# Will this change to a Trainium2 kernel pass its check?

The kernel runs 3 model parts in a row (vitl, musicgen, llama1b) on the 8 cores of one Trainium2 chip. It is written with Tile and Bass and kept as a source tree under src/, which a build step joins into one file. The check builds it, runs it in the instruction-level simulator with the race detector on, and compares the outputs with a reference. The source before the change passes.

## The change

~~~diff
--- a/src/common/arena.py
+++ b/src/common/arena.py
@@ -2,7 +2,7 @@
 KB = 1024
 WEIGHTS = 112 * KB
 CONSTS = WEIGHTS
-STATE = CONSTS + 7 * KB
+STATE = CONSTS + 8 * KB
 END = 206 * KB
 BANKS = 8
 class Arena:
--- a/src/common/attend.py
+++ b/src/common/attend.py
@@ -59,8 +59,8 @@
     nc.tensor.wait_ge(s.dve, n.dve + 8)
     for b in range(NT):
         fold(1, b)
-    for h in range(2):
-        weigh(h).then_inc(s.pe, 1)
+    weigh(0)
+    weigh(1).then_inc(s.pe, 1)
     def maxima(h, i):
         w = 128 * (i + 1) if causal else T
         nc.vector.wait_ge(s.pe, n.pe + 3 * h + i + 1)
@@ -75,11 +75,7 @@
     maxima(1, 1)
     maxima(1, 2)
     topT_out(1)
-    for h in range(2):
-        H = slice(64 * h, 64 * h + 64)
-        nc.vector.wait_ge(s.pe, n.pe + 16 + h)
-        nc.vector.reciprocal(sb["rec"][H, :], k.ps[H, 6, :T]).then_inc(s.dve, 1)
-    nc.vector.wait_ge(s.dve, n.dve + 10)
+    nc.vector.wait_ge(s.act, n.act + 9)
     nc.vector.tensor_tensor(by_token(sb["mixT"][:]), natural(k.ps[:, 5, :T]), natural(sb["rec"][:]), ALU.mult).then_inc(s.dve, 1)
     nc.scalar.wait_ge(s.pe, n.pe + 7)
     nc.scalar.copy(v[:], narrow(k, 7)[:, 0:T].rearrange("p (i e) -> p i e", i=NT)).then_inc(s.act, 1)
@@ -87,5 +83,9 @@
         for b in range(NT):
             nc.scalar.wait_ge(s.pe, n.pe + 9 + 4 * h + b)
             nc.scalar.activation(p[:, h, b, lo(b) :], k.ps[:, KEYED[h][b], lo(b) : T], ACT.Exp, scale=SCALE).then_inc(s.act, 1)
-    return n._replace(pe=n.pe + 17, act=n.act + 7, dve=n.dve + 11)
+    nc.scalar.wait_ge(s.pe, n.pe + 16)
+    nc.scalar.activation(sb["rec"][:], k.ps[:, 6, :T], ACT.Ln).then_inc(s.act, 1)
+    nc.scalar.wait_ge(s.act, n.act + 8)
+    nc.scalar.activation(sb["rec"][:], sb["rec"][:], ACT.Exp, scale=-1.0).then_inc(s.act, 1)
+    return n._replace(pe=n.pe + 16, act=n.act + 9, dve=n.dve + 9)
 
--- a/src/common/consts.py
+++ b/src/common/consts.py
@@ -5,7 +5,7 @@
 TABLE, _END = arena.stack(arena.CONSTS, [
     ("ident", [128, 128], BF), ("mask_qk", [128, 128], BF), ("mask_kq", [128, 128], BF), ("ones", [128, 64], BF),
     ("picks", [128, NT, 64], BF), ("half2", [2, 2, 64], BF), ("sel8", [8, 4, 2, 64], BF), ("minus3", [3, 3, 128], BF),
-    ("minus8", [8, 8, 128], BF), ("pick16", [128, 32], BF), ("odd", [128, 2, 32], BF), ("neghalf", [128, 1], FP)])
+    ("minus8", [8, 8, 128], BF), ("pick16", [128, 32], BF), ("odd", [128, 2, 32], BF), ("neghalf", [128, 1], FP), ("zeros", [128, 512], BF)])
 assert _END <= arena.STATE
 def diagonal(nc, t, pattern, value):
     nc.gpsimd.affine_select(t, t, pattern, ALU.not_equal, value, base=0, channel_multiplier=1)
@@ -26,13 +26,14 @@
         t = g.affine_select(c[name][:], c[name][:], [[-q, 128]], ALU.is_ge, NEG, base=0, channel_multiplier=q)
     t.then_inc(s.gp, 1)
     v = nc.vector
+    v.memset(c["zeros"][:], 0.0).then_inc(s.dve, 1)
     v.memset(c["ones"][:], 1.0)
     for name in ("mixall0", "mixall1"):
         v.memset(c[name][:, 384:], 0.0)
     for name in ("picks", "pick16", "odd", "own"):
         t = v.memset(c[name][:], 0.0)
     t.then_inc(s.dve, 1)
-    v.wait_ge(s.dve, n.dve + 1)
+    v.wait_ge(s.dve, n.dve + 2)
     v.wait_ge(s.gp, n.gp + 2)
     with nc.allow_low_precision("sums of one 1 and zeros"):
         for i in range(NT):
@@ -42,5 +43,5 @@
         src = c["ident"][:, 64 * h : 64 * h + 32].rearrange("p (i j o) -> p i j o", i=2, o=2)[:, :, :, 1]
         t = v.tensor_copy(c["odd"][:, h, :16].rearrange("p (i j) -> p i j", j=8), src)
     t.then_inc(s.dve, 1)
-    return n._replace(gp=n.gp + 3, dve=n.dve + 2)
+    return n._replace(gp=n.gp + 3, dve=n.dve + 3)
 
--- a/src/common/mlp.py
+++ b/src/common/mlp.py
@@ -1,10 +1,11 @@
-from src.common import exchange
+from src.common import exchange, warm
 from src.common.norm_rows import PIECE_TILES
 from src.common.sems import AG_SLOTS, RING, RS_SLOTS
 from src.common.shapes import D, HALF, NT, T, by_token, natural
 DOWN = (7, 1, 2, 3, 4, 5)
 def up(k, n, w, first, parts, piece, leave):
     nc, sb, s = k.nc, k.sb, k.s
+    warm.idle(k, 14)
     nc.tensor.wait_ge(s.dve, n.dve)
     for a in range(2):
         slot = (piece + a) % AG_SLOTS
@@ -45,6 +46,8 @@
         if piece + i >= RS_SLOTS:
             nc.gpsimd.wait_ge(s.rs_free, 16 * ((piece + i) // RS_SLOTS))
         exchange.scatter(k, sb[f"rs{slot}"][:], sb["part"][:, i, :], s.rs[slot], "R (S j) c -> S (R j) c")
+    nc.tensor.wait_ge(s.dve, n.dve + 1)
+    warm.idle(k, 12)
     return n._replace(pe=n.pe + 6, act=n.act + 3, dve=n.dve + 3, tx=n.tx + 3)
 def collect(k, n, piece, tell):
     nc, sb, s = k.nc, k.sb, k.s
--- a/src/common/norm_rows.py
+++ b/src/common/norm_rows.py
@@ -1,3 +1,4 @@
+from src.common import warm
 from src.common.shapes import ALU, HALF, OWN
 PIECE_TILES = ((0, 1, 4, 5), (2, 3, 6, 7))
 def run(k, n, src, ready, eps, gain, shift, mine):
@@ -13,18 +14,20 @@
     v.wait_ge(s.dve, n.dve + 2)
     v.bn_aggr(mv[low, 0:2], st[low, :]).then_inc(s.dve, 1)
     v.wait_ge(s.dve, n.dve + 3)
-    v.tensor_scalar(mv[low, 2:3], mv[low, 1:2], eps, None, ALU.add)
     v.tensor_copy(mv[up, 0:1], mv[low, 0:1]).then_inc(s.dve, 1)
     v.wait_ge(s.dve, n.dve + 4)
     v.scalar_tensor_tensor(hg[:], src, mv[:, 0:1], gain, ALU.subtract, ALU.mult).then_inc(s.dve, 1)
-    v.wait_ge(s.gp, n.gp + 1)
+    v.wait_ge(s.gp, n.gp + 2)
     v.tensor_copy(mv[up, 3:4], mv[low, 3:4]).then_inc(s.dve, 1)
     v.wait_ge(s.dve, n.dve + 6)
     v.tensor_scalar(scale[:], sb["ident"][:], mv[:, 3:4], None, ALU.mult).then_inc(s.dve, 1)
-    nc.gpsimd.wait_ge(s.dve, n.dve + 4)
+    nc.gpsimd.wait_ge(s.dve, n.dve + 3)
+    nc.gpsimd.tensor_scalar(mv[low, 2:3], mv[low, 1:2], eps, None, ALU.add).then_inc(s.gp, 1)
+    nc.gpsimd.wait_ge(s.gp, n.gp + 1)
     nc.gpsimd.tensor_tensor(mv[low, 3:4], mv[low, 2:3], sb["neghalf"][low, :], ALU.pow).then_inc(s.gp, 1)
     for a in range(2):
         nc.tensor.matmul(k.ps[:, 1 + a, 0:256], lhsT=shift, rhs=sb["sel8"][:, 2 * a : 2 * a + 2, :, :].rearrange("q k n l -> q (k n l)"), start=True, stop=False)
+    warm.idle(k, 9)
     nc.tensor.wait_ge(s.dve, n.dve + 7)
     for a in range(2):
         for b in range(2):
@@ -38,7 +41,7 @@
     nc.scalar.copy(*out(0)).then_inc(s.act, 1)
     v.wait_ge(s.pe, n.pe + 2)
     v.tensor_copy(*out(1)).then_inc(s.dve, 1)
-    return n._replace(pe=n.pe + 2, act=n.act + 1, dve=n.dve + 8, gp=n.gp + 1)
+    return n._replace(pe=n.pe + 2, act=n.act + 1, dve=n.dve + 8, gp=n.gp + 2)
 def keep(k, n, src):
     nc, sb, s = k.nc, k.sb, k.s
     nc.scalar.copy(sb["hi"][:], src).then_inc(s.act, 1)
--- a/src/common/stream.py
+++ b/src/common/stream.py
@@ -4,6 +4,9 @@
     n: int
     dst: Any
     src: Any
+def check(loads):
+    assert [x.n for x in loads] == list(range(len(loads)))
+    return loads
 def issue(k, loads, after=()):
     for sem, value in after:
         k.nc.sync.wait_ge(sem, value)
--- /dev/null
+++ b/src/common/warm.py
@@ -0,0 +1,6 @@
+BANK = 7
+def idle(k, products, bank=BANK):
+    z = k.sb["zeros"]
+    for _ in range(products):
+        k.nc.tensor.matmul(k.ps[:, bank, :], lhsT=z[:, 0:128], rhs=z[:], start=True, stop=True)
+
--- a/src/llama1b/norm.py
+++ b/src/llama1b/norm.py
@@ -1,4 +1,4 @@
-from src.common import exchange
+from src.common import exchange, warm
 from src.common.shapes import ALU
 from src.llama1b import config as cfg
 def gain(k, n):
@@ -30,6 +30,7 @@
     v.tensor_copy(mv[up, 3:4], mv[low, 3:4]).then_inc(s.dve, 1)
     v.wait_ge(s.dve, n.dve + 6)
     v.tensor_scalar(sb["scale"][:, 0:32].rearrange("p (h t) -> p h t", h=2), sb["odd"][:, :, :16], mv[:, 3:4], None, ALU.mult).then_inc(s.dve, 1)
+    warm.idle(k, 10)
     nc.tensor.wait_ge(s.dve, n.dve + 7)
     for q in range(4):
         t = nc.tensor.matmul(k.ps[:, 1, 32 * q : 32 * q + 32], lhsT=y1[:, 128 * q : 128 * q + 128], rhs=sb["scale"][:, 0:32], start=True, stop=True)
--- a/src/llama1b/plan.py
+++ b/src/llama1b/plan.py
@@ -12,8 +12,9 @@
 assert BACK_END <= plan.TABLE["rec"][2]
 GAIN, END = arena.stack(plan.LAYERS + 21 * KB, [("gv", [16, 128], BF), ("gcol", [128, 16], FP)])
 TABLE = WEIGHTS | FRONT | BACK | GAIN
-def loads(k, name, at, src):
-    return parts(at, k.sb[name][:], tiles(k.io[src]), 4)
+def loads(k):
+    rows = ((cfg.GATE, "l_wgate", "gate"), (cfg.UP, "l_wup", "up"), (cfg.DOWN, "l_wdn", "down"))
+    return [x for at, name, c in rows for x in parts(at, k.sb[name][:], tiles(k.io["llama1b_w_" + c]), 4)]
 def vectors(k):
     return [(k.sb["gv"][:], k.io["llama1b_g_m"].rearrange("(k p) -> k p", p=128))]
 
--- a/src/musicgen/attention.py
+++ b/src/musicgen/attention.py
@@ -1,9 +1,10 @@
-from src.common import attend, exchange, qkv
+from src.common import attend, exchange, qkv, warm
 from src.common.gather import arrivals, tile
 from src.common.norm_rows import PIECE_TILES
 from src.musicgen import config as cfg
 def run(k, n):
     s, sb = k.s, k.sb
+    warm.idle(k, 14)
     n = qkv.run(k, n, ("m_wq", "m_wk", "m_wv"), cfg.WQ, lambda kk: tile(k, cfg.GATHER_IN, kk), PIECE_TILES[0] + PIECE_TILES[1], arrivals(k, cfg.GATHER_IN))
     n = attend.run(k, n, causal=True)
     k.nc.gpsimd.wait_ge(s.dve, n.dve)
--- a/src/musicgen/cross.py
+++ b/src/musicgen/cross.py
@@ -58,10 +58,12 @@
                 nc.tensor.matmul(k.ps[H, 3, 48 * r : 48 * r + 48], lhsT=kv[:, r, 1, H], rhs=cp[:, r, h, :], start=True, stop=True)
             t = nc.tensor.matmul(k.ps[H, 4, 192 * b : 192 * b + 192].rearrange("p (r l) -> p r l", r=4), lhsT=sb["ones"][:], rhs=cp[:, 4 * b : 4 * b + 4, h, :], start=True, stop=True)
     t.then_inc(s.pe, 1)
-    nc.vector.wait_ge(s.pe, n.pe + 6)
-    flat = lambda t: t[:].rearrange("p r l -> p (r l)")
-    nc.vector.reciprocal(flat(sb["crec"]), k.ps[:, 4, 0:384]).then_inc(s.dve, 1)
-    nc.vector.wait_ge(s.dve, n.dve + 4)
-    nc.vector.tensor_tensor(sb["cmix"][:, 0:384], k.ps[:, 3, 0:384], flat(sb["crec"]), ALU.mult).then_inc(s.dve, 1)
-    return n._replace(pe=n.pe + 6, act=n.act + 2, dve=n.dve + 5)
+    flat = sb["crec"][:].rearrange("p r l -> p (r l)")
+    nc.scalar.wait_ge(s.pe, n.pe + 6)
+    nc.scalar.activation(flat, k.ps[:, 4, 0:384], ACT.Ln).then_inc(s.act, 1)
+    nc.scalar.wait_ge(s.act, n.act + 3)
+    nc.scalar.activation(flat, flat, ACT.Exp, scale=-1.0).then_inc(s.act, 1)
+    nc.vector.wait_ge(s.act, n.act + 4)
+    nc.vector.tensor_tensor(sb["cmix"][:, 0:384], k.ps[:, 3, 0:384], flat, ALU.mult).then_inc(s.dve, 1)
+    return n._replace(pe=n.pe + 6, act=n.act + 4, dve=n.dve + 4)
 
--- a/src/musicgen/mlp.py
+++ b/src/musicgen/mlp.py
@@ -3,9 +3,12 @@
 from src.musicgen import config as cfg
 def run(k, n):
     nc, s, sb = k.nc, k.s, k.sb
+    nc.scalar.preload_act_table(ACT.Gelu_apprx_tanh)
     def leave(m):
         nc.scalar.wait_ge(s.pe, n.pe + m + 1)
         nc.scalar.activation(sb["hid"][:, m, :], k.ps[:, 3 + m, :T], ACT.Gelu_apprx_tanh).then_inc(s.act, 1)
     n = mlp.up(k, n, "m_wup", cfg.WUP, 2, cfg.GATHER_MLP, leave)._replace(act=n.act + 4)
-    return mlp.down(k, n, "m_wdn", cfg.WDN, 2, cfg.REDUCE, (s.act, n.act), piece_in=cfg.GATHER_MLP, tell=False)
+    n = mlp.down(k, n, "m_wdn", cfg.WDN, 2, cfg.REDUCE, (s.act, n.act), piece_in=cfg.GATHER_MLP, tell=False)
+    nc.scalar.preload_act_table(ACT.Silu)
+    return n
 
--- a/src/musicgen/plan.py
+++ b/src/musicgen/plan.py
@@ -20,16 +20,11 @@
     sb, io = k.sb, k.io
     return [Load(cfg.MEM, sb["mem"][:], io["musicgen_mem"]),
             Load(cfg.WCK, sb["m_wck"][:], tiles(io["musicgen_w_ck"])), Load(cfg.WCV, sb["m_wcv"][:], tiles(io["musicgen_w_cv"]))]
-def loads_attention(k):
+def loads(k):
     sb, io = k.sb, k.io
+    two = lambda at, c: parts(at, sb["m_w" + c][:], tiles(io["musicgen_w_" + {"up": "up", "dn": "down"}.get(c, c)]), 2)
     out = [Load(cfg.WQ + j, sb["m_w" + c][:], tiles(io["musicgen_w_" + c])) for j, c in enumerate("qkv")]
-    return out + parts(cfg.WO, sb["m_wo"][:], tiles(io["musicgen_w_o"]), 2)
-def loads_cross(k):
-    sb, io = k.sb, k.io
-    return [x for at, c in ((cfg.WCQ, "cq"), (cfg.WCO, "co")) for x in parts(at, sb["m_w" + c][:], tiles(io["musicgen_w_" + c]), 2)]
-def loads_mlp(k):
-    sb, io = k.sb, k.io
-    return parts(cfg.WUP, sb["m_wup"][:], tiles(io["musicgen_w_up"]), 2) + parts(cfg.WDN, sb["m_wdn"][:], tiles(io["musicgen_w_down"]), 2)
+    return out + two(cfg.WO, "o") + two(cfg.WCQ, "cq") + two(cfg.WCO, "co") + two(cfg.WUP, "up") + two(cfg.WDN, "dn")
 def vectors(k):
     io, sb, out = k.io, k.sb, []
     for i, c in enumerate("acm"):
--- a/src/schedule.py
+++ b/src/schedule.py
@@ -1,68 +1,78 @@
 from concourse import bass
-from src.common import consts, exchange, outputs, stream
+from src.common import consts, exchange, outputs, stream, warm
 from src.common.section import close, section
 from src.common.shapes import HALF, J, NT
 from src.llama1b import config as l_cfg, down as l_down, gate_up as l_gate_up, norm as l_norm, plan as l_plan
 from src.musicgen import attention as m_attention, config as m_cfg, cross as m_cross, mlp as m_mlp, norm_in as m_norm
 from src.musicgen import out as m_out, plan as m_plan, project as m_project, project_cross as m_project_cross, source as m_source
 from src.vitl import attention as v_attention, config as v_cfg, mlp as v_mlp, norm_in as v_norm, out as v_out, plan as v_plan, project as v_project
+EXP_LN = "natural_log_exp_and_others"
 def own_rows(k):
     pid = k.nc.scalar.partition_id()
     x, own = k.io["vitl_x"], k.sb["own"]
     return [(own[64 * h + J * i : 64 * h + J * i + J, :], x[bass.ds(pid * J + 128 * i, J), HALF * h : HALF * h + HALF]) for i in range(NT) for h in range(2)]
-def vitl(k, n):
+def loads(k):
+    return stream.check(v_plan.loads_front(k) + m_plan.loads_source(k) + v_plan.loads_mlp(k) + m_plan.loads(k) + l_plan.loads(k))
+def vitl(k, n, w):
     nc, s = k.nc, k.s
     with section(k, "vitl", s.done[0]):
-        stream.issue(k, v_plan.loads_in(k))
+        nc.scalar.preload_act_table_set(EXP_LN)
+        stream.issue(k, w[0:8])
         stream.vectors(k, nc.scalar, v_cfg.VEC_IN, v_plan.vectors_in(k))
         n = consts.build(k, n)
-        nc.scalar.wait_ge(s.dve, 1)
+        nc.scalar.wait_ge(s.dve, 2)
         stream.vectors(k, nc.scalar, v_cfg.VEC_OWN, own_rows(k))
         stream.vectors(k, nc.scalar, v_cfg.VEC_MID, v_plan.vectors_mid(k))
+        nc.tensor.wait_ge(s.dve, 1)
+        warm.idle(k, 24)
         n = v_norm.run(k, n)
         nc.gpsimd.wait_ge(s.pe, n.pe)
         exchange.tell(k, s.entered, release=[k.sb["x"][:], k.sb["xn"][:]])
         n = n._replace(tx=1)
-        stream.issue(k, m_plan.loads_source(k), after=[(s.pe, n.pe)])
-        stream.issue(k, v_plan.loads_mlp(k))
+        stream.issue(k, w[8:15], after=[(s.pe, n.pe)])
+        n = v_attention.run(k, n)
+        n = m_source.run(k, n)
+        warm.idle(k, 8)
+        stream.issue(k, w[15:19], after=[(s.mix[0], 16)])
         stream.vectors(k, nc.sync, m_cfg.VEC, m_plan.vectors(k))
-        n = v_attention.run(k, n)
-        stream.issue(k, m_plan.loads_attention(k))
-        n = m_source.run(k, n)
         n = v_project.run(k, n)
-        stream.issue(k, m_plan.loads_cross(k))
+        stream.issue(k, w[19:21], after=[(s.ag[1], 16)])
         n = v_mlp.run(k, n)
-        stream.issue(k, m_plan.loads_mlp(k))
+        stream.issue(k, w[21:22], after=[(s.rs[2], 16)])
         n = v_out.run(k, n)
         close(k, n)
     return n
-def musicgen(k, n):
+def musicgen(k, n, w):
     nc, s = k.nc, k.s
     with section(k, "musicgen", s.done[1], [(s.stored[0], "y0all")]):
         n = m_norm.run(k, n)
         n = outputs.send(k, n, "y0", "y0all", s.rows[0])
-        stream.issue(k, l_plan.loads(k, "l_wgate", l_cfg.GATE, "llama1b_w_gate"))
+        stream.issue(k, w[22:28], after=[(s.ag[3], 16)])
         n = m_attention.run(k, n)
+        warm.idle(k, 10)
         nc.gpsimd.wait_ge(s.rows[0], 96)
         nc.gpsimd.nop().then_inc(s.stored[0], 1)
+        stream.issue(k, w[28:33], after=[(s.mix[1], 16)])
         n = m_project.run(k, n)
         n = m_cross.queries(k, n)
-        stream.issue(k, l_plan.loads(k, "l_wup", l_cfg.UP, "llama1b_w_up"), after=[(s.pe, n.pe)])
         n = m_cross.run(k, n)
         n = m_project_cross.run(k, n)
-        stream.issue(k, l_plan.loads(k, "l_wdn", l_cfg.DOWN, "llama1b_w_down"), after=[(s.pe, n.pe)])
+        stream.issue(k, w[33:35], after=[(s.ag[1], 32)])
+        n = m_mlp.run(k, n)
+        stream.issue(k, w[35:36], after=[(s.rs[1], 32)])
         stream.vectors(k, nc.sync, l_cfg.VEC, l_plan.vectors(k))
-        n = m_mlp.run(k, n)
         n = m_out.run(k, n)
         close(k, n)
     return n
-def llama1b(k, n):
+def llama1b(k, n, w):
     nc, s = k.nc, k.s
     chunks = range(l_cfg.CHUNKS)
     with section(k, "llama1b", s.done[2], [(s.stored[1], "y1all")] + [(s.stored[2 + c], f"y2_{c}") for c in chunks]):
+        n = l_norm.run(k, n)
         n = l_norm.gain(k, n)
-        n = l_norm.run(k, n._replace(act=n.act))
         n = outputs.send(k, n, "y1", "y1all", s.rows[1])
+        stream.issue(k, w[36:40], after=[(s.lh, 16)])
+        warm.idle(k, 12)
         n = l_gate_up.run(k, n)
         nc.gpsimd.wait_ge(s.rows[1], 96)
         nc.gpsimd.nop().then_inc(s.stored[1], 1)
@@ -74,10 +84,11 @@
     return n
 def run(k, n, outs):
     store = lambda out, name: k.nc.sync.dma_start(out=out.rearrange("(i p) c -> p i c", p=128), in_=k.sb[name][:])
-    n = vitl(k, n)
-    n = musicgen(k, n)
+    w = loads(k)
+    n = vitl(k, n, w)
+    n = musicgen(k, n, w)
     store(outs[0], "y0all")
-    n = llama1b(k, n)
+    n = llama1b(k, n, w)
     store(outs[1], "y1all")
     for c in range(l_cfg.CHUNKS):
         k.nc.sync.dma_start(out=outs[2][:, HALF * c : HALF * c + HALF], in_=k.sb[f"y2_{c}"][: l_cfg.OUT, :])
--- a/src/vitl/mlp.py
+++ b/src/vitl/mlp.py
@@ -4,6 +4,7 @@
 def run(k, n):
     nc, s, sb = k.nc, k.s, k.sb
     sig, hid, vcol = sb["sig"], sb["hid"], sb["vcol"]
+    nc.scalar.preload_act_table(ACT.Sigmoid)
     def leave(m):
         bank = k.ps[:, 3 + m, :T]
         nc.scalar.wait_ge(s.pe, n.pe + m + 1)
@@ -13,5 +14,7 @@
         nc.vector.wait_ge(s.act, n.act + m + 1)
         nc.vector.scalar_tensor_tensor(hid[:, m, :], bank, vcol[:, 19 + m : 20 + m], sig[:, m % 2, :], ALU.add, ALU.mult).then_inc(s.dve, 1)
     n = mlp.up(k, n, "v_wup", cfg.WUP, 2, 0, leave)._replace(act=n.act + 4, dve=n.dve + 4)
-    return mlp.down(k, n, "v_wdn", cfg.WDN, 2, 0, (s.dve, n.dve), piece_in=0, tell=True)
+    n = mlp.down(k, n, "v_wdn", cfg.WDN, 2, 0, (s.dve, n.dve), piece_in=0, tell=True)
+    nc.scalar.preload_act_table_set("natural_log_exp_and_others")
+    return n
 
--- a/src/vitl/plan.py
+++ b/src/vitl/plan.py
@@ -15,7 +15,7 @@
     ("v_bo", [2, HALF], BF), ("v_bdn", [2, HALF], BF)])
 TABLE = WEIGHTS | OTHERS | {
     "x": ([128, NT, D], BF, X_AT), "xn": ([128, NT, D], BF, XN_AT), "hT": ([128, KT, T], BF, HT_AT)}
-def loads_in(k):
+def loads_front(k):
     sb, io = k.sb, k.io
     out = [Load(cfg.X + i, sb["x"][:, i, :], io["vitl_x"][128 * i : 128 * i + 128, :]) for i in range(NT)]
     out += [Load(cfg.WQ + j, sb["v_w" + c][:], tiles(io["vitl_w_" + c])) for j, c in enumerate("qkv")]
~~~

## Review

The diff moves the eps addition in src/common/norm_rows.py from the vector engine to gpsimd and raises the gp count of run from 1 to 2. Starting from that hunk: which tiles, waits and increments stand in the whole of run, and which later functions of the file share the gp and dve counts?

~~~text
$ cat -n src/common/norm_rows.py | sed -n '1,60p'
1	from src.common.shapes import ALU, HALF, OWN
2	PIECE_TILES = ((0, 1, 4, 5), (2, 3, 6, 7))
3	def run(k, n, src, ready, eps, gain, shift, mine):
4	    nc, sb, s = k.nc, k.sb, k.s
5	    st, mv, hg, scale = (sb[c] for c in ("stats", "mv", "hg", "scale"))
6	    up, low = slice(64, 128), slice(0, 64)
7	    v = nc.vector
8	    for sem, value in ready:
9	        v.wait_ge(sem, value)
10	    v.bn_stats(st[:, 0:6], src).then_inc(s.dve, 1)
11	    v.wait_ge(s.dve, n.dve + 1)
12	    v.tensor_copy(st[low, 6:12], st[up, 0:6]).then_inc(s.dve, 1)
13	    v.wait_ge(s.dve, n.dve + 2)
14	    v.bn_aggr(mv[low, 0:2], st[low, :]).then_inc(s.dve, 1)
15	    v.wait_ge(s.dve, n.dve + 3)
16	    v.tensor_scalar(mv[low, 2:3], mv[low, 1:2], eps, None, ALU.add)
17	    v.tensor_copy(mv[up, 0:1], mv[low, 0:1]).then_inc(s.dve, 1)
18	    v.wait_ge(s.dve, n.dve + 4)
19	    v.scalar_tensor_tensor(hg[:], src, mv[:, 0:1], gain, ALU.subtract, ALU.mult).then_inc(s.dve, 1)
20	    v.wait_ge(s.gp, n.gp + 1)
21	    v.tensor_copy(mv[up, 3:4], mv[low, 3:4]).then_inc(s.dve, 1)
22	    v.wait_ge(s.dve, n.dve + 6)
23	    v.tensor_scalar(scale[:], sb["ident"][:], mv[:, 3:4], None, ALU.mult).then_inc(s.dve, 1)
24	    nc.gpsimd.wait_ge(s.dve, n.dve + 4)
25	    nc.gpsimd.tensor_tensor(mv[low, 3:4], mv[low, 2:3], sb["neghalf"][low, :], ALU.pow).then_inc(s.gp, 1)
26	    for a in range(2):
27	        nc.tensor.matmul(k.ps[:, 1 + a, 0:256], lhsT=shift, rhs=sb["sel8"][:, 2 * a : 2 * a + 2, :, :].rearrange("q k n l -> q (k n l)"), start=True, stop=False)
28	    nc.tensor.wait_ge(s.dve, n.dve + 7)
29	    for a in range(2):
30	        for b in range(2):
31	            at = 128 * (2 * a + b)
32	            t = nc.tensor.matmul(k.ps[:, 1 + a, 128 * b : 128 * b + 128], lhsT=hg[:, at : at + 128], rhs=scale[:], start=False, stop=b == 1)
33	        t.then_inc(s.pe, 1)
34	    def out(a):
35	        return (mine[:, 4 * a : 4 * a + 4, :].rearrange("p (n b) l -> p b n l", n=2),
36	                k.ps[:, 1 + a, 0:256].rearrange("p (b n l) -> p b n l", b=2, n=2)[:, :, :, :OWN])
37	    nc.scalar.wait_ge(s.pe, n.pe + 1)
38	    nc.scalar.copy(*out(0)).then_inc(s.act, 1)
39	    v.wait_ge(s.pe, n.pe + 2)
40	    v.tensor_copy(*out(1)).then_inc(s.dve, 1)
41	    return n._replace(pe=n.pe + 2, act=n.act + 1, dve=n.dve + 8, gp=n.gp + 1)
42	def keep(k, n, src):
43	    nc, sb, s = k.nc, k.sb, k.s
44	    nc.scalar.copy(sb["hi"][:], src).then_inc(s.act, 1)
45	    nc.vector.wait_ge(s.act, n.act + 1)
46	    nc.vector.tensor_tensor(sb["lo"][:], src, sb["hi"][:], ALU.subtract).then_inc(s.dve, 1)
47	    return n._replace(act=n.act + 1, dve=n.dve + 1)
~~~

The read showed that run in src/common/norm_rows.py takes src, ready and shift from its callers. Where are norm_rows.run, s.gp and bank 7 in src/?

~~~text
$ grep -rnE 'norm_rows\.|s\.gp\b|gp=|ps\[[^,]*, 7|narrow\(k, 7|DOWN|KEYED' src
src/vitl/norm_in.py:12:        nc.vector.wait_ge(s.gp, n.gp + i + 1)
src/vitl/norm_in.py:23:        nc.gpsimd.tensor_tensor(mv[:, i, 3:4], mv[:, i, 2:3], sb["neghalf"][:], ALU.pow).then_inc(s.gp, 1)
src/vitl/norm_in.py:30:    nc.tensor.wait_ge(s.gp, n.gp - 1)
src/vitl/norm_in.py:43:    return n._replace(pe=n.pe + 4, act=n.act + 4, dve=n.dve + 17, gp=n.gp + 3)
src/vitl/project.py:12:    n = norm_rows.run(k, n, src, [(s.pe, n.pe)], cfg.EPS, sb["gain0"][:], sb["shift0"][:], sb["mine0"])
src/vitl/project.py:15:    return norm_rows.keep(k, n, src)
src/musicgen/cross.py:42:    nc.tensor.transpose(narrow(k, 7)[0:8, 0:128], sb["ctop"][:], sb["ident"][:]).then_inc(s.pe, 1)
src/musicgen/cross.py:44:    nc.vector.tensor_copy(sb["ctopT"][:].rearrange("r h l -> r (h l)"), narrow(k, 7)[0:8, 0:128]).then_inc(s.dve, 1)
src/musicgen/norm_in.py:6:    n = norm_rows.run(k, n, sb["y0"][:], [(s.act, n.act), (s.vec[cfg.VEC], 16 * 9)], cfg.EPS, sb["gain1"][:], sb["shift1"][:], sb["mine1"])
src/musicgen/source.py:24:    nc.gpsimd.memset(sb["cq"][:], 0.0).then_inc(s.gp, 1)
src/musicgen/source.py:27:    return n._replace(pe=n.pe + 2, act=n.act + 1, dve=n.dve + 1, gp=n.gp + 1, tx=n.tx + 1)
src/musicgen/project.py:9:    n = norm_rows.run(k, n, src, [(s.pe, n.pe)], cfg.EPS, sb["gain2"][:], sb["shift2"][:], sb["mine0"])
src/musicgen/project.py:11:    return norm_rows.keep(k, n, src)
src/musicgen/project_cross.py:10:    n = norm_rows.run(k, n, src, [(s.pe, n.pe)], cfg.EPS, sb["gain3"][:], sb["shift3"][:], sb["mine1"])
src/musicgen/project_cross.py:13:    return norm_rows.keep(k, n, src)
src/schedule.py:53:        stream.issue(k, l_plan.loads(k, "l_wdn", l_cfg.DOWN, "llama1b_w_down"), after=[(s.pe, n.pe)])
src/common/section.py:17:    nc.gpsimd.wait_ge(s.gp, n.gp)
src/common/norm_rows.py:20:    v.wait_ge(s.gp, n.gp + 1)
src/common/norm_rows.py:25:    nc.gpsimd.tensor_tensor(mv[low, 3:4], mv[low, 2:3], sb["neghalf"][low, :], ALU.pow).then_inc(s.gp, 1)
src/common/norm_rows.py:41:    return n._replace(pe=n.pe + 2, act=n.act + 1, dve=n.dve + 8, gp=n.gp + 1)
src/common/mlp.py:5:DOWN = (7, 1, 2, 3, 4, 5)
src/common/mlp.py:35:            bank = k.ps[:, DOWN[2 * i + h], :]
src/common/consts.py:18:    g.memset(c["neghalf"][:], -0.5).then_inc(s.gp, 1)
src/common/consts.py:19:    g.wait_ge(s.gp, n.gp + 1)
src/common/consts.py:20:    g.affine_select(c["ident"][:], c["ident"][:], [[-1, 128]], ALU.not_equal, 1.0, base=0, channel_multiplier=1).then_inc(s.gp, 1)
src/common/consts.py:27:    t.then_inc(s.gp, 1)
src/common/consts.py:36:    v.wait_ge(s.gp, n.gp + 2)
src/common/consts.py:45:    return n._replace(gp=n.gp + 3, dve=n.dve + 2)
src/common/sems.py:30:        pe=own("pe"), act=own("act"), dve=own("dve"), gp=own("gp"),
src/common/attend.py:2:KEYED = ((6, 0, 1), (2, 3, 4))
src/common/attend.py:16:        bank = k.ps[:, KEYED[h][b], :]
src/common/attend.py:21:        bank = k.ps[:, KEYED[h][b], :]
src/common/attend.py:26:        nc.tensor.transpose(narrow(k, 7)[0:3, 512 + 128 * h : 640 + 128 * h], top[:, h, 0:3], sb["ident"][:]).then_inc(s.pe, 1)
src/common/attend.py:41:        t = nc.tensor.transpose(narrow(k, 7)[:, 128 * i : 128 * i + 128], sb["vT"][:, 128 * i : 128 * i + 128], sb["ident"][:])
src/common/attend.py:70:        nc.vector.tensor_copy(topT[:, h, :], narrow(k, 7)[0:3, 512 + 128 * h : 640 + 128 * h]).then_inc(s.dve, 1)
src/common/attend.py:85:    nc.scalar.copy(v[:], narrow(k, 7)[:, 0:T].rearrange("p (i e) -> p i e", i=NT)).then_inc(s.act, 1)
src/common/attend.py:89:            nc.scalar.activation(p[:, h, b, lo(b) :], k.ps[:, KEYED[h][b], lo(b) : T], ACT.Exp, scale=SCALE).then_inc(s.act, 1)
src/llama1b/down.py:12:    for load in range(cfg.DOWN, cfg.DOWN + 4):
src/llama1b/norm.py:28:    nc.gpsimd.tensor_tensor(mv[low, 3:4], mv[low, 4:5], sb["neghalf"][low, :], ALU.pow).then_inc(s.gp, 1)
src/llama1b/norm.py:29:    v.wait_ge(s.gp, n.gp + 1)
(45 lines in all)
~~~

The grep placed the callers in vitl/project.py, musicgen/norm_in.py, musicgen/project.py and musicgen/project_cross.py, and bank 7 in attend.py, cross.py and mlp.py; it cut the list at 40 of 45 and did not show s.rs, s.mix or s.lh. What runs before norm_rows.run at musicgen/norm_in.py line 6, whose ready pair names s.act and a vector load?

~~~text
$ cat -n src/musicgen/norm_in.py | sed -n '1,20p'
1	from src.common import norm_rows
2	from src.common.gather import send
3	from src.musicgen import config as cfg
4	def run(k, n):
5	    s, sb = k.s, k.sb
6	    n = norm_rows.run(k, n, sb["y0"][:], [(s.act, n.act), (s.vec[cfg.VEC], 16 * 9)], cfg.EPS, sb["gain1"][:], sb["shift1"][:], sb["mine1"])
7	    return send(k, n, "mine1", cfg.GATHER_IN)
~~~

Lines 4-7 answered: nothing precedes the norm, and the ready pairs are s.act and 16*9 on s.vec[VEC], whose loads the diff moves behind a wait on s.mix[0] in nc.sync. Hazards in view: weights landing on live tiles, counts on s.mix, s.ag and s.rs, bank 7, llama's swapped norm and gain, rec precision. How does stream.py choose a semaphore for a load and a vector?

~~~text
$ cat -n src/common/stream.py | sed -n '1,40p'
1	from typing import Any, NamedTuple
2	from src.common.sems import RING
3	class Load(NamedTuple):
4	    n: int
5	    dst: Any
6	    src: Any
7	def issue(k, loads, after=()):
8	    for sem, value in after:
9	        k.nc.sync.wait_ge(sem, value)
10	    for n, dst, src in loads:
11	        if n >= RING:
12	            k.nc.sync.wait_ge(k.s.load[n % RING], 16 * (n // RING))
13	        k.nc.sync.dma_start(out=dst, in_=src).then_inc(k.s.load[n % RING], 16)
14	def vectors(k, engine, batch, pairs):
15	    for dst, src in pairs:
16	        engine.dma_start(out=dst, in_=src).then_inc(k.s.vec[batch], 16)
17	def tiles(w):
18	    return w.rearrange("(k p) m -> p k m", p=128)
19	def parts(first, dst, src, count):
20	    step = dst.shape[1] // count
21	    return [Load(first + a, dst[:, step * a : step * a + step, :], src[:, step * a : step * a + step, :]) for a in range(count)]
~~~

stream.py showed loads cycling over RING semaphores of s.load, each load from number 8 on waiting for the earlier laps of its semaphore. From arena.STATE and arena.stack in the diff: which placement lines and asserts define the weights, the state tiles and their offsets in the plans of src/?

~~~text
$ grep -rnE 'arena\.|KB|_AT\b|assert|\("(rec|crec|zeros|gv|stats|mv|hg|sh|y0|p)"' src
src/main.py:18:    sb = arena.place_all(consts.TABLE, plan.TABLE, v_plan.TABLE, m_plan.TABLE, l_plan.TABLE)
src/main.py:20:    schedule.run(Kit(tc, nc, sems.allocate(tc), sb, arena.psum, io), Counts(), outs)
src/vitl/plan.py:2:from src.common.arena import BF, FP, KB
src/vitl/plan.py:8:    "v_wq": ([128, KT, 128], BF, 0), "v_wk": ([128, KT, 128], BF, 2 * KB), "v_wv": ([128, KT, 128], BF, 4 * KB),
src/vitl/plan.py:9:    "v_wo": ([128, KT, D], BF, 6 * KB), "v_wup": ([128, KT, 512], BF, 22 * KB), "v_wdn": ([128, 4, D], BF, 30 * KB),
src/vitl/plan.py:11:X_AT, XN_AT, HT_AT = LAYERS, LAYERS + 6 * KB, LAYERS + 12 * KB
src/vitl/plan.py:12:OTHERS, END = arena.stack(LAYERS + 18 * KB, [
src/vitl/plan.py:17:    "x": ([128, NT, D], BF, X_AT), "xn": ([128, NT, D], BF, XN_AT), "hT": ([128, KT, T], BF, HT_AT)}
src/musicgen/plan.py:2:from src.common.arena import BF, KB
src/musicgen/plan.py:8:    "m_wck": ([128, cfg.MK, 128], BF, 38 * KB), "m_wcv": ([128, cfg.MK, 128], BF, 38 * KB + 1536),
src/musicgen/plan.py:9:    "m_wq": ([128, KT, 128], BF, 41 * KB), "m_wk": ([128, KT, 128], BF, 43 * KB), "m_wv": ([128, KT, 128], BF, 45 * KB),
src/musicgen/plan.py:10:    "m_wo": ([128, KT, D], BF, 47 * KB), "m_wcq": ([128, KT, D], BF, 63 * KB), "m_wco": ([128, KT, D], BF, 79 * KB),
src/musicgen/plan.py:11:    "m_wup": ([128, KT, 512], BF, 96 * KB), "m_wdn": ([128, 4, D], BF, 104 * KB),
src/musicgen/plan.py:13:OTHERS, END = arena.stack(LAYERS, [
src/musicgen/plan.py:16:    ("ctop", [128, CORES], BF), ("ctopT", [CORES, 2, 64], BF), ("crec", [128, CORES, OWN], arena.FP),
src/common/arena.py:2:KB = 1024
src/common/arena.py:3:WEIGHTS = 112 * KB
src/common/arena.py:5:STATE = CONSTS + 7 * KB
src/common/arena.py:6:END = 206 * KB
src/common/arena.py:17:        assert offset % 32 == 0 and offset + size <= END, (name, offset, size)
src/common/norm_rows.py:5:    st, mv, hg, scale = (sb[c] for c in ("stats", "mv", "hg", "scale"))
src/common/consts.py:5:TABLE, _END = arena.stack(arena.CONSTS, [
src/common/consts.py:9:assert _END <= arena.STATE
src/common/plan.py:6:    ("hg", [128, HALF], BF), ("stats", [128, 12], FP), ("mv", [128, 8], FP), ("scale", [128, 128], BF),
src/common/plan.py:8:    ("y0", [128, HALF], BF), ("y1", [128, HALF], BF),
src/common/plan.py:11:    ("top", [128, 2, 4], BF), ("topT", [3, 2, 128], BF), ("p", [128, 2, NT, T], BF), ("rec", [128, T], FP), ("mixT", [128, CORES, OWN], BF),
src/common/plan.py:18:TABLE, LAYERS = arena.stack(arena.STATE, ROWS)
src/common/exchange.py:4:    assert t.ins.remote_sem_inc() == 16 and t.ins.local_sem_inc() == LOCAL
src/common/exchange.py:7:    assert t.ins.remote_sem_inc() == 16 and t.ins.local_sem_inc() == LOCAL
src/common/exchange.py:10:    assert t.ins.remote_sem_inc() == 16 and t.ins.local_sem_inc() == LOCAL
src/build.py:87:            assert isinstance(n.ctx, ast.Load) and n.lineno == n.end_lineno, f"{at}: not supported"
src/llama1b/plan.py:2:from src.common.arena import BF, FP, KB
src/llama1b/plan.py:7:    "l_wgate": ([128, 16, 1024], BF, 0), "l_wup": ([128, 16, 1024], BF, 32 * KB), "l_wdn": ([128, 8, 2048], BF, 64 * KB)}
src/llama1b/plan.py:8:FRONT, FRONT_END = arena.stack(plan.LAYERS, [
src/llama1b/plan.py:11:BACK, BACK_END = arena.stack(plan.TABLE["q2"][2], [("lpart", [128, 2048], BF), *((f"y2_{c}", [128, HALF], BF) for c in range(cfg.CHUNKS))])
src/llama1b/plan.py:12:assert BACK_END <= plan.TABLE["rec"][2]
src/llama1b/plan.py:13:GAIN, END = arena.stack(plan.LAYERS + 21 * KB, [("gv", [16, 128], BF), ("gcol", [128, 16], FP)])
~~~

The grep gave the weight offsets: vitl ends at 38 KB, where m_wck begins, l_wup starts at 32 KB, and everything stacked from arena.STATE moves by 1 KB below a limit of 206 KB; rec is FP. To total the stacks and see which tiles overlap from LAYERS on, which rows, shapes, constants and load numbers do the plan, shape, semaphore and config files list?

~~~text
$ grep -rnE '\(f?"[a-z0-9_{}]+", \[|^[A-Z][A-Z0-9_, ]* = [^k]*[0-9(]|mix=|load=|ag=|rs=|lh=|vec=' src
src/main.py:8:COLS, ROWS, VEC = (None, ALL), (ALL, None), (ALL,)
src/vitl/config.py:1:EPS = 1e-5
src/vitl/config.py:2:X, WQ, WO, WUP, WDN = 0, 3, 6, 11, 13
src/vitl/config.py:3:VEC_IN, VEC_OWN, VEC_MID = 0, 1, 2
src/vitl/config.py:4:SIGMOID = 1.702
src/vitl/norm_in.py:3:NORMED = (8, 12, 13)
src/vitl/plan.py:11:X_AT, XN_AT, HT_AT = LAYERS, LAYERS + 6 * KB, LAYERS + 12 * KB
src/vitl/plan.py:13:    ("own", [128, HALF], BF), ("vp", [23, 128], BF), ("vcol", [128, 24], FP), ("bup_s", [128, 4], FP),
src/vitl/plan.py:14:    ("st_in", [128, NT, 12], FP), ("mv_in", [128, NT, 4], FP),
src/vitl/plan.py:15:    ("v_bo", [2, HALF], BF), ("v_bdn", [2, HALF], BF)])
src/musicgen/cross.py:5:ORDER = PIECE_TILES[0] + PIECE_TILES[1]
src/musicgen/config.py:1:EPS = 1e-5
src/musicgen/config.py:2:MK = 6
src/musicgen/config.py:3:MEM, WCK, WCV = 8, 9, 10
src/musicgen/config.py:4:WQ, WO, WCQ, WCO, WUP, WDN = 15, 18, 20, 22, 24, 26
src/musicgen/config.py:5:VEC = 3
src/musicgen/config.py:6:GATHER_IN, GATHER_MLP, REDUCE = 2, 4, 3
src/musicgen/plan.py:14:    ("mem", [128, 128 * cfg.MK], BF), ("memT", [128, cfg.MK, 128], BF), ("kvmine", [128, 2, 128], BF),
src/musicgen/plan.py:15:    ("kv", [128, CORES, 2, 128], BF), ("cq", [128, CORES, 2, 64], BF), ("cp", [128, CORES, 2, OWN], BF),
src/musicgen/plan.py:16:    ("ctop", [128, CORES], BF), ("ctopT", [CORES, 2, 64], BF), ("crec", [128, CORES, OWN], arena.FP),
src/musicgen/plan.py:17:    ("cmix", [128, CORES * OWN + 16], BF), ("y1all", [128, NT, D], BF)])
src/common/arena.py:2:KB = 1024
src/common/arena.py:3:WEIGHTS = 112 * KB
src/common/arena.py:5:STATE = CONSTS + 7 * KB
src/common/arena.py:6:END = 206 * KB
src/common/arena.py:7:BANKS = 8
src/common/arena.py:11:        nc.alloc_sbuf_tensor("arena", [128, END + 32], U8)
src/common/arena.py:12:        self.psum = nc.alloc_psum_tensor("banks", [128, BANKS, 512], F32)
src/common/arena.py:37:BF, FP = BF16, F32
src/common/norm_rows.py:2:PIECE_TILES = ((0, 1, 4, 5), (2, 3, 6, 7))
src/common/mlp.py:5:DOWN = (7, 1, 2, 3, 4, 5)
src/common/rows.py:3:BANK = 0
src/common/consts.py:4:NEG = -(2.0 ** 100)
src/common/consts.py:6:    ("ident", [128, 128], BF), ("mask_qk", [128, 128], BF), ("mask_kq", [128, 128], BF), ("ones", [128, 64], BF),
src/common/consts.py:7:    ("picks", [128, NT, 64], BF), ("half2", [2, 2, 64], BF), ("sel8", [8, 4, 2, 64], BF), ("minus3", [3, 3, 128], BF),
src/common/consts.py:8:    ("minus8", [8, 8, 128], BF), ("pick16", [128, 32], BF), ("odd", [128, 2, 32], BF), ("neghalf", [128, 1], FP)])
src/common/plan.py:6:    ("hg", [128, HALF], BF), ("stats", [128, 12], FP), ("mv", [128, 8], FP), ("scale", [128, 128], BF),
src/common/plan.py:7:    ("mine0", [128, KT, OWN], BF), ("mine1", [128, KT, OWN], BF), ("hi", [128, HALF], BF), ("lo", [128, HALF], BF),
src/common/plan.py:8:    ("y0", [128, HALF], BF), ("y1", [128, HALF], BF),
src/common/plan.py:9:    *((f"gain{i}", [128, HALF], BF) for i in range(4)), *((f"shift{i}", [8, 128], BF) for i in range(4)),
(86 lines in all)
~~~

The rows gave GATHER_IN 2, GATHER_MLP 4, REDUCE 3, load numbers, and gains and shifts in the common plan; the 86 lines were cut, so slot counts remain unseen. In norm_rows.py line 27 the tensor engine reads shift before any wait of run, while ready is waited by vector. Which engine waits on s.vec, s.load, s.mix, s.ag, s.rs or s.lh, and where?

~~~text
$ grep -rnE 's\.vec|\.load\[|s\.mix|s\.lh|wait_ge\(.*(ag|rs)\[|(SLOTS|RING)[A-Z_, ]*=|"(ag|rs|mix|lh|vec|load)|gather\.wait|def section|def close|shift[0-9]' src
src/vitl/norm_in.py:15:        nc.vector.wait_ge(s.load[cfg.X + i], 16)
src/vitl/norm_in.py:31:    nc.tensor.wait_ge(s.vec[cfg.VEC_IN], 16 * 6)
src/vitl/project.py:6:    nc.tensor.wait_ge(s.vec[cfg.VEC_OWN], 16 * 6)
src/vitl/project.py:7:    nc.tensor.wait_ge(s.vec[cfg.VEC_MID], 16 * 5)
src/vitl/project.py:9:    nc.tensor.wait_ge(s.mix[0], 16)
src/vitl/project.py:10:    n = rows.project(k, n, "mixall0", "v_wo", cfg.WO, 2)
src/vitl/project.py:12:    n = norm_rows.run(k, n, src, [(s.pe, n.pe)], cfg.EPS, sb["gain0"][:], sb["shift0"][:], sb["mine0"])
src/vitl/plan.py:35:    out.append((sb["shift0"][:], io["vitl_b_m"].rearrange("(k p) -> k p", p=128)))
src/vitl/attention.py:11:    exchange.scatter(k, sb["mixall0"][:, :384].rearrange("p (r l) -> p r l", r=8), sb["mixT"][:], s.mix[0], "R p S t -> S p R t")
src/musicgen/cross.py:11:        nc.tensor.wait_ge(s.load[load % RING], 16 * (load // RING + 1))
src/musicgen/norm_in.py:6:    n = norm_rows.run(k, n, sb["y0"][:], [(s.act, n.act), (s.vec[cfg.VEC], 16 * 9)], cfg.EPS, sb["gain1"][:], sb["shift1"][:], sb["mine1"])
src/musicgen/source.py:8:        nc.tensor.wait_ge(s.load[load % RING], 16 * (load // RING + 1))
src/musicgen/project.py:6:    nc.tensor.wait_ge(s.mix[1], 16)
src/musicgen/project.py:7:    n = rows.project(k, n, "mixall1", "m_wo", cfg.WO, 2)
src/musicgen/project.py:9:    n = norm_rows.run(k, n, src, [(s.pe, n.pe)], cfg.EPS, sb["gain2"][:], sb["shift2"][:], sb["mine0"])
src/musicgen/attention.py:10:    exchange.scatter(k, sb["mixall1"][:, :384].rearrange("p (r l) -> p r l", r=8), sb["mixT"][:], s.mix[1], "R p S t -> S p R t")
src/musicgen/project_cross.py:10:    n = norm_rows.run(k, n, src, [(s.pe, n.pe)], cfg.EPS, sb["gain3"][:], sb["shift3"][:], sb["mine1"])
src/common/section.py:3:def section(k, name, done, stored=()):
src/common/section.py:12:def close(k, n):
src/common/stream.py:12:            k.nc.sync.wait_ge(k.s.load[n % RING], 16 * (n // RING))
src/common/stream.py:13:        k.nc.sync.dma_start(out=dst, in_=src).then_inc(k.s.load[n % RING], 16)
src/common/stream.py:16:        engine.dma_start(out=dst, in_=src).then_inc(k.s.vec[batch], 16)
src/common/mlp.py:11:        nc.tensor.wait_ge(s.ag[slot], 16 * ((piece + a) // AG_SLOTS + 1))
src/common/mlp.py:14:                nc.tensor.wait_ge(s.load[load % RING], 16 * (load // RING + 1))
src/common/mlp.py:18:                                     rhs=by_token(sb[f"ag{slot}"][:, :, q, :]), start=a + q == 0, stop=a * q == 3)
src/common/mlp.py:27:        nc.tensor.wait_ge(s.load[load % RING], 16 * (load // RING + 1))
src/common/mlp.py:31:        exchange.tell(k, s.ag_free, release=[sb[f"ag{piece_in % AG_SLOTS}"][:], sb[f"ag{(piece_in + 1) % AG_SLOTS}"][:]])
src/common/mlp.py:47:        exchange.scatter(k, sb[f"rs{slot}"][:], sb["part"][:, i, :], s.rs[slot], "R (S j) c -> S (R j) c")
src/common/mlp.py:53:        nc.tensor.wait_ge(s.rs[slot], 16 * ((piece + i) // RS_SLOTS + 1))
src/common/mlp.py:55:            t = nc.tensor.matmul(k.ps[64 * h : 64 * h + 64, 0, :], lhsT=sb["picks"][:, i, :], rhs=sb[f"rs{slot}"][:, HALF * h : HALF * h + HALF], start=False, stop=i == NT - 1)
src/common/mlp.py:59:        exchange.tell(k, s.rs_free, release=[sb[f"rs{slot}"][:] for slot in slots])
src/common/rows.py:15:            nc.tensor.wait_ge(s.load[load % RING], 16 * (load // RING + 1))
src/common/consts.py:30:    for name in ("mixall0", "mixall1"):
src/common/plan.py:11:    ("top", [128, 2, 4], BF), ("topT", [3, 2, 128], BF), ("p", [128, 2, NT, T], BF), ("rec", [128, T], FP), ("mixT", [128, CORES, OWN], BF),
src/common/plan.py:12:    ("mixall0", [128, CORES * OWN + 16], BF), ("mixall1", [128, CORES * OWN + 16], BF),
src/common/plan.py:14:    *((f"ag{i}", [128, CORES, 4, OWN], BF) for i in range(AG_SLOTS)),
src/common/plan.py:15:    *((f"rs{i}", [128, D], BF) for i in range(RS_SLOTS)),
src/common/sems.py:2:RING = 8
src/common/sems.py:3:AG_SLOTS = 4
src/common/sems.py:4:RS_SLOTS = 4
(62 lines in all)
~~~

The lines showed a single wait on s.vec for musicgen's batch, by the vector engine through norm_in.py line 6, while the tensor engine reads shift1 at norm_rows.py line 27 before waiting; RING is 8, AG_SLOTS and RS_SLOTS are 4. section.py lines 3 and 12 hold section and close: do they order the vector loads of nc.sync before the tensor engine in musicgen?

~~~text
$ cat -n src/common/section.py | sed -n '1,30p'
1	from contextlib import contextmanager
2	@contextmanager
3	def section(k, name, done, stored=()):
4	    nc = k.nc
5	    listed = {(sem, 1): [k.sb[t][:]] for sem, t in stored}
6	    k.sb.used.clear()
7	    with k.tc.tile_critical(name=name, done=listed):
8	        yield
9	        for engine in (nc.tensor, nc.vector, nc.scalar, nc.gpsimd, nc.sync):
10	            engine.nop().then_inc(done, 1)
11	        listed[(done, 5)] = [k.sb[t][:] for t in sorted(k.sb.used - {t for _, t in stored})] + [k.ps[:]]
12	def close(k, n):
13	    s, nc = k.s, k.nc
14	    nc.tensor.wait_ge(s.pe, n.pe)
15	    nc.scalar.wait_ge(s.act, n.act)
16	    nc.vector.wait_ge(s.dve, n.dve)
17	    nc.gpsimd.wait_ge(s.gp, n.gp)
18	    nc.gpsimd.wait_ge(s.sent, 16 * n.tx)
~~~

section.py showed that done counts a nop of nc.sync, which follows its issued instructions, and no wait on s.vec. In the diff the musicgen vectors follow w[15:19], and of the loads nc.sync then observes only older ones (RING 8) before that nop, so shift1 in norm_in is an open hazard. Which rule does the race detector use for DMA completion and same-queue order?

~~~text
$ grep -rnE '([Rr]ace.?[Dd]etect|vector.?clock|happens.before|[Ff][Ii][Ff][Oo]|in.order|same queue)' docs
(library or docs, not printed)
~~~

The grep pointed to docs/trainium-docs/engines/05-dma-engines.md lines 131 and 425; by line 425, descriptors that share both a queue and an SDMA engine start in order, and when a later one completes, an earlier one is sure to have finished its reads, though not its writes; the detector's own rule was not shown. Do the library sources or stubs state how the detector orders DMAs of one queue and their semaphore increments?

~~~text
$ grep -rnE '[Rr]ace.{0,60}(DMA|dma|queue)|(DMA|dma|queue).{0,60}[Rr]ace|dma.{0,40}(in order|ordered|complet.{0,20}order)|detect_race' lib/concourse
(library or docs, not printed)
~~~

The library lines showed a parameter detect_race_conditions with default True in bass.py line 1412 and a mention of RaceDetector in a docstring of bass_interp.py, line 1825, but no rule for one queue. docs/trainium-docs/engines/05-dma-engines.md, pointed to at lines 131 and 425, treats the order: does that page say whether a waited later DMA covers an earlier write?

~~~text
$ grep -rnE '[Rr]ace|HWDGE ordering|guaranteed|semaphore.{0,80}(order|earlier|FIFO)|same (ring|queue)' docs/trainium-docs/engines/05-dma-engines.md
(library or docs, not printed)
~~~

By the page, a strongly ordered write lands after every earlier write of its SDMA engine (line 42), while (lines 427 and 520) a shared queue does not put a DMA behind an earlier one whose written bytes it reads; the detector's rule was not shown. Line 131, named by the grep, states the HWDGE ordering: does an observed later load of nc.sync cover earlier vector loads, so that the order in which the diff issues them decides shift1?

~~~text
$ cat -n docs/trainium-docs/engines/05-dma-engines.md | sed -n '129,146p'
(library or docs, not printed)
~~~

Line 131 answers yes for shared SDMA engines: the increment of an observed later load lands after earlier writes of those engines. In the source, load 27 waits for load 19, issued behind the musicgen vectors; in the change the last lap waits in vitl are for loads 11, 12 and 13, ahead of them. What does the check report of shift1, read at norm_rows.py line 27?

## Verdict

1. The change moves musicgen's vector loads on nc.sync from before v_attention to behind w[15:19]. norm_in.py line 6 makes norm_rows.run wait for 16*9 on s.vec[VEC], but lines 8-9 place that wait on vector. At line 27 the tensor engine reads shift1 before its own wait at line 28.
2. Before: loads 15 to 27 followed the vectors. stream.py line 12 with RING 8 made load 27 wait for 16*3 on s.load[3], thus loads 3, 11 and 19. On each SDMA engine that load 19 uses, its increment lands behind that engine's earlier writes (DMA page, line 131); that these engines include those of the shift1 load was not read. The nop of nc.sync (section.py lines 9-10) likely carried that order to the tensor engine in musicgen.
3. Now: behind the vectors vitl issues loads 19, 20 and 21, whose lap waits reach loads 11, 12 and 13, all ahead of the vectors. The nop proves issue, not landing. The line 28 wait comes after the read. This weighs most: a data race on shift1, though the bytes have likely landed. The detector's exact rule was not read.
4. The eps addition is closed: gpsimd waits for bn_aggr at dve + 3, its pow for gp + 1, vector for gp + 2.
5. Precision of rec and crec is closed by FP in the plans; attend's Ln and Exp wait on pe + 16 and act + 8.
6. Open, weighed lower: l_wup's first part (32 to 40 KB) over m_wck at 38 KB, bank 7 in the MLP, llama's swapped norm and gain, the total size below 206 KB.

Forecast: data race.

## The check

~~~text
tile_stack_vitl_musicgen_llama1b.py: 40 modules, 1148 lines
E   concourse.bass_interp.WorkerRaceCondition: Worker process crashed during simulation: 1 (exit code 1), 3 (exit code 1), 5 (exit code 1), 6 (exit code 1), 7 (exit code 1), 8 (exit code 1)
E   Worker 1 raised bass_rust.RaceCondition: Single-core race (core 0)
E   READ(timed_kernel/shift1_122) without proper synchronization with prior op WRITE(timed_kernel/shift1_122) that updates vec3 to 48, but this READ only waited on vec3 >= 0. The prior op is SDMA packets on HWDGE queue of SP (qSPDynamicHW) engines 0,1,2,3,4,5,6,7 (#21 on engine 0).
E   Prior Instruction I-594 :  SP DMACopy out=[dt.bfloat16@timed_kernel/shift1_122_set:[[128, 8], [1, 128]]] in=[dt.bfloat16@musicgen_b_a_set:[[128, 8], [1, 128]]] queue=qSPDynamicHW mode=Copy oob_is_err=True cce_op=AluOpType.bypass single_packet=False ant_dge_precooked=True  update:S[vec3]+=16 layer=timed_kernel
E   Current Instruction I-862 :  PE Matmult out=[dt.float32@banks_set+512:[[4096, 128], [1, 256]]] in=[dt.bfloat16@timed_kernel/sel8_100_set:[[512, 8], [1, 256]], dt.bfloat16@timed_kernel/shift1_122_set:[[128, 8], [1, 128]]] start_tensor_calc=True stop_tensor_calc=False tile_size=(32, 128) tile_position=(0, 0)  layer=timed_kernel
E   Prior WRITE AP: PhysicalAccessPattern(ap=[[128, 8], [1, 128]], offset=0, dtype=dt.bfloat16, dynamic_ap_info=None, memref='timed_kernel/shift1_122', memsetref='timed_kernel/shift1_122_set', shape_register=None, bass_ap=None)
E   Current READ AP: PhysicalAccessPattern(ap=[[128, 8], [1, 128]], offset=0, dtype=dt.bfloat16, dynamic_ap_info=None, memref='timed_kernel/shift1_122', memsetref='timed_kernel/shift1_122_set', shape_register=None, bass_ap=None)
E   Shadow view of prior WRITE:420
E   Shadow view of current READ:420
E   Prior Instruction Traceback:
E     File "test_sim_stack_vitl_musicgen_llama1b.py", line 1161, in test_tile_stack_vitl_musicgen_llama1b
E       _rtest()
E     File "test_sim_stack_vitl_musicgen_llama1b.py", line 867, in test_tile_stack_vitl_musicgen_llama1b
E       _ret = tile_stack_vitl_musicgen_llama1b_kernel(tc, ins, outs)
E     File "src/main.py:20, in tile_stack_vitl_musicgen_llama1b_kernel
E       schedule__run(common_shapes__Kit(tc, nc, common_sems__allocate(tc), sb, arena.psum, io), common_shapes__Counts(), outs)
E     File "src/schedule.py:88, in schedule__run
E       n = schedule__vitl(k, n, w)
E     File "src/schedule.py:37, in schedule__vitl
E       common_stream__vectors(k, nc.sync, musicgen_config__VEC, musicgen_plan__vectors(k))
E     File "src/common/stream.py:19, in common_stream__vectors
E       engine.dma_start(out=dst, in_=src).then_inc(k.s.vec[batch], 16)
E   Current Instruction Traceback:
E     File "test_sim_stack_vitl_musicgen_llama1b.py", line 1161, in test_tile_stack_vitl_musicgen_llama1b
E       _rtest()
E     File "test_sim_stack_vitl_musicgen_llama1b.py", line 867, in test_tile_stack_vitl_musicgen_llama1b
E       _ret = tile_stack_vitl_musicgen_llama1b_kernel(tc, ins, outs)
E     File "src/main.py:20, in tile_stack_vitl_musicgen_llama1b_kernel
E       schedule__run(common_shapes__Kit(tc, nc, common_sems__allocate(tc), sb, arena.psum, io), common_shapes__Counts(), outs)
E     File "src/schedule.py:89, in schedule__run
E       n = schedule__musicgen(k, n, w)
E     File "src/schedule.py:48, in schedule__musicgen
E       n = musicgen_norm_in__run(k, n)
E     File "src/musicgen/norm_in.py:6, in musicgen_norm_in__run
E       n = common_norm_rows__run(k, n, sb["y0"][:], [(s.act, n.act), (s.vec[musicgen_config__VEC], 16 * 9)], musicgen_config__EPS, sb["gain1"][:], sb["shift1"][:], sb["mine1"])
E     File "src/common/norm_rows.py:29, in common_norm_rows__run
E       nc.tensor.matmul(k.ps[:, 1 + a, 0:256], lhsT=shift, rhs=sb["sel8"][:, 2 * a : 2 * a + 2, :, :].rearrange("q k n l -> q (k n l)"), start=True, stop=False)
E   caused by RuntimeError: in instruction I-862: OpDebugInfo(OpDebugInfoData { op_name: None, tensorizer_id: None, filename: Some("tile_stack_vitl_musicgen_llama1b.py"), lineno: Some(428), bass_funcname: Some("common_norm_rows__run"), kernel_name: Some("test_tile_stack_vitl_musicgen_llama1b:timed_kernel"), 
E   (The other workers' errors are in this exception's `raised`, and on stderr.)
1 failed
~~~

## Finding the cause

The check reported the race on shift1: the matmul of norm_rows.py, line 29 of the changed file, reads it having only waited on vec3 >= 0, and nc.sync's vector load is unordered. Workers 3, 5, 6, 7 and 8 also stopped. Do their messages in check.log name the same tile and instruction, or another hazard that the patch must cure?

~~~text
$ grep -rnE 'without proper synchronization|Worker [0-9]+ raised|Current Instruction I-|SemaphoreRace' check.log
404:E   Worker 1 raised bass_rust.RaceCondition: Single-core race (core 0)
405:E   READ(timed_kernel/shift1_122) without proper synchronization with prior op WRITE(timed_kernel/shift1_122) that updates vec3 to 48, but this READ only waited on vec3 >= 0. The prior op is SDMA packets on HWDGE queue of SP (qSPDynamicHW) engines 0,1,2,3,4,5,6,7 (#21 on engine 0).
408:E   Current Instruction I-862 :  PE Matmult out=[dt.float32@banks_set+512:[[4096, 128], [1, 256]]] in=[dt.bfloat16@timed_kernel/sel8_100_set:[[512, 8], [1, 256]], dt.bfloat16@timed_kernel/shift1_122_set:[[128, 8], [1, 128]]] start_tensor_calc=True stop_tensor_calc=False tile_size=(32, 128) tile_position=(0, 0)  lay
~~~

The race message names vec3 as the count that the matmul never waited on. Before a wait of the tensor engine is added in musicgen/norm_in.py, the batch's number of loads must be known: which tiles does vectors in src/musicgen/plan.py load, and do they make the 9 that norm_in.py line 6 expects?

~~~text
$ grep -rnE 'def vectors|out\.append|out \+=|for i, c|gain|shift|return out' src/musicgen/plan.py
27:    return out + two(cfg.WO, "o") + two(cfg.WCQ, "cq") + two(cfg.WCO, "co") + two(cfg.WUP, "up") + two(cfg.WDN, "dn")
28:def vectors(k):
30:    for i, c in enumerate("acm"):
31:        gain = io["musicgen_g_" + c].rearrange("(n f) -> n f", n=2)
32:        out += [(sb[f"gain{i + 1}"][64 * h : 64 * h + 64, :], gain[h : h + 1, :].broadcast_to([64, HALF])) for h in range(2)]
33:        out.append((sb[f"shift{i + 1}"][:], io["musicgen_b_" + c].rearrange("(k p) -> k p", p=128)))
34:    return out
~~~

The one printed message, worker 1's, names the load of shift1 counting vec3 to 48 and matmul I-862; lines 30-33 of musicgen/plan.py give 3 times 2 gains plus 1 shift, 9 loads. Does a tensor wait for 16*9 on that batch, ahead of norm_rows.run, cure the race, and does another one stand behind it?

The message names matmul I-862 reading shift1 after waiting only on vec3 >= 0, unordered with the load that raises vec3 to 48. The read is norm_rows.py line 29 of the changed file; ready, with 16*9 on s.vec[VEC], is waited on by vector, and the tensor engine's wait comes after the read. Before, the vectors stood ahead of load 15, and nc.sync's lap wait for load 27 observed load 19 behind them, which likely passed the order on through the section's nop. The change issues stream.vectors after w[15:19]; the lap waits of loads 19, 20 and 21 then observe loads 11, 12 and 13, all ahead of the vectors, so nothing orders the landing of shift1 before the read.

~~~diff
--- a/src/musicgen/norm_in.py
+++ b/src/musicgen/norm_in.py
@@ -3,6 +3,7 @@
 from src.musicgen import config as cfg
 def run(k, n):
     s, sb = k.s, k.sb
+    k.nc.tensor.wait_ge(s.vec[cfg.VEC], 16 * 9)
     n = norm_rows.run(k, n, sb["y0"][:], [(s.act, n.act), (s.vec[cfg.VEC], 16 * 9)], cfg.EPS, sb["gain1"][:], sb["shift1"][:], sb["mine1"])
     return send(k, n, "mine1", cfg.GATHER_IN)
 
~~~

The tensor engine now waits for all 9 loads of the batch before it reads shift1, so this race should go. The loads need nothing from musicgen, so no cycle is expected. The check will likely pass, although hazards left open, such as l_wup over m_wck, could still show.

~~~text
tile_stack_vitl_musicgen_llama1b.py: 40 modules, 1149 lines
E   concourse.bass_interp.WorkerRaceCondition: Worker process crashed during simulation: 1 (exit code 1), 2 (exit code 1), 4 (exit code 1), 5 (exit code 1), 7 (exit code 1), 8 (exit code 1)
E   Worker 1 raised bass_rust.RaceCondition: Single-core race (core 0)
E   READ(timed_kernel/gcol_202) without proper synchronization with prior op WRITE(timed_kernel/gcol_202) which is DVE instruction #115, but this READ is only synchronized with DVE instructions through #114.
E   Prior Instruction I-1565 : DVE TensorCopy wait:S[pe]>=87 out=[dt.float32@timed_kernel/gcol_202_set:[[16, 128], [1, 16]]] in=[dt.bfloat16@banks_set+2048:[[8192, 128], [1, 16]]]  update:S[dve]++1 layer=timed_kernel
E   Current Instruction I-1594 : DVE TensorTensor wait:S[lh]>=16 out=[dt.bfloat16@timed_kernel/lh0_191_set:[[1024, 128], [1, 1024]]] in=[dt.bfloat16@timed_kernel/lhall_190_set:[[1024, 128], [1, 1024]], dt.float32@timed_kernel/gcol_202_set:[[16, 128], [0, 8], [1, 8], [0, 16]]] op=AluOpType.mult  update:S[dve]++1 layer=timed_kernel
E   Prior WRITE AP: PhysicalAccessPattern(ap=[[16, 128], [1, 16]], offset=0, dtype=dt.float32, dynamic_ap_info=None, memref='timed_kernel/gcol_202', memsetref='timed_kernel/gcol_202_set', shape_register=None, bass_ap=None)
E   Current READ AP: PhysicalAccessPattern(ap=[[16, 128], [0, 8], [1, 8], [0, 16]], offset=0, dtype=dt.float32, dynamic_ap_info=None, memref='timed_kernel/gcol_202', memsetref='timed_kernel/gcol_202_set', shape_register=None, bass_ap=None)
E   Shadow view of prior WRITE:1039
E   Shadow view of current READ:1093
E   Prior Instruction Traceback:
E     File "test_sim_stack_vitl_musicgen_llama1b.py", line 1161, in test_tile_stack_vitl_musicgen_llama1b
E       _rtest()
E     File "test_sim_stack_vitl_musicgen_llama1b.py", line 867, in test_tile_stack_vitl_musicgen_llama1b
E       _ret = tile_stack_vitl_musicgen_llama1b_kernel(tc, ins, outs)
E     File "src/main.py:20, in tile_stack_vitl_musicgen_llama1b_kernel
E       schedule__run(common_shapes__Kit(tc, nc, common_sems__allocate(tc), sb, arena.psum, io), common_shapes__Counts(), outs)
E     File "src/schedule.py:91, in schedule__run
E       n = schedule__llama1b(k, n, w)
E     File "src/schedule.py:72, in schedule__llama1b
E       n = llama1b_norm__gain(k, n)
E     File "src/llama1b/norm.py:10, in llama1b_norm__gain
E       nc.vector.tensor_copy(sb["gcol"][:], turned).then_inc(s.dve, 1)
E   Current Instruction Traceback:
E     File "test_sim_stack_vitl_musicgen_llama1b.py", line 1161, in test_tile_stack_vitl_musicgen_llama1b
E       _rtest()
E     File "test_sim_stack_vitl_musicgen_llama1b.py", line 867, in test_tile_stack_vitl_musicgen_llama1b
E       _ret = tile_stack_vitl_musicgen_llama1b_kernel(tc, ins, outs)
E     File "src/main.py:20, in tile_stack_vitl_musicgen_llama1b_kernel
E       schedule__run(common_shapes__Kit(tc, nc, common_sems__allocate(tc), sb, arena.psum, io), common_shapes__Counts(), outs)
E     File "src/schedule.py:91, in schedule__run
E       n = schedule__llama1b(k, n, w)
E     File "src/schedule.py:76, in schedule__llama1b
E       n = llama1b_gate_up__run(k, n)
E     File "src/llama1b/gate_up.py:11, in llama1b_gate_up__run
E       engine.tensor_tensor(sb[f"lh{half}"][:], sb["lhall"][:], g, common_shapes__ALU.mult).then_inc(sem, 1)
E   caused by RuntimeError: in instruction I-1594: OpDebugInfo(OpDebugInfoData { op_name: None, tensorizer_id: None, filename: Some("tile_stack_vitl_musicgen_llama1b.py"), lineno: Some(292), bass_funcname: Some("llama1b_gate_up__run"), kernel_name: Some("test_tile_stack_vitl_musicgen_llama1b:timed_kernel"), 
E   (The other workers' errors are in this exception's `raised`, and on stderr.)
1 failed
~~~

The race on shift1 is gone from the report, and another stands behind it: vector writes gcol in gain, norm.py line 10, and vector reads it in gate_up.py line 11 synchronized one instruction short. Which waits and increments stand in gain and in run of src/llama1b/norm.py, whose calls the change swapped?

~~~text
$ cat -n src/llama1b/norm.py | sed -n '1,60p'
1	from src.common import exchange, warm
2	from src.common.shapes import ALU
3	from src.llama1b import config as cfg
4	def gain(k, n):
5	    nc, sb, s = k.nc, k.sb, k.s
6	    nc.tensor.wait_ge(s.vec[cfg.VEC], 16)
7	    turned = k.ps[:, 2, :].bitcast(sb["gv"][:].dtype)[:, 0:16]
8	    nc.tensor.transpose(turned, sb["gv"][:], sb["ident"][:16, :16]).then_inc(s.pe, 1)
9	    nc.vector.wait_ge(s.pe, n.pe + 1)
10	    nc.vector.tensor_copy(sb["gcol"][:], turned).then_inc(s.dve, 1)
11	    return n._replace(pe=n.pe + 1, dve=n.dve + 1)
12	def run(k, n):
13	    nc, sb, s = k.nc, k.sb, k.s
14	    st, mv, y1 = sb["stats"], sb["mv"], sb["y1"]
15	    up, low = slice(64, 128), slice(0, 64)
16	    v = nc.vector
17	    v.wait_ge(s.act, n.act)
18	    v.bn_stats(st[:, 0:6], y1[:]).then_inc(s.dve, 1)
19	    v.wait_ge(s.dve, n.dve + 1)
20	    v.tensor_copy(st[low, 6:12], st[up, 0:6]).then_inc(s.dve, 1)
21	    v.wait_ge(s.dve, n.dve + 2)
22	    v.bn_aggr(mv[low, 0:2], st[low, :]).then_inc(s.dve, 1)
23	    v.wait_ge(s.dve, n.dve + 3)
24	    v.scalar_tensor_tensor(mv[low, 2:3], mv[low, 0:1], mv[low, 0:1], mv[low, 1:2], ALU.mult, ALU.add).then_inc(s.dve, 1)
25	    v.wait_ge(s.dve, n.dve + 4)
26	    v.tensor_scalar(mv[low, 4:5], mv[low, 2:3], cfg.EPS, None, ALU.add).then_inc(s.dve, 1)
27	    nc.gpsimd.wait_ge(s.dve, n.dve + 5)
28	    nc.gpsimd.tensor_tensor(mv[low, 3:4], mv[low, 4:5], sb["neghalf"][low, :], ALU.pow).then_inc(s.gp, 1)
29	    v.wait_ge(s.gp, n.gp + 1)
30	    v.tensor_copy(mv[up, 3:4], mv[low, 3:4]).then_inc(s.dve, 1)
31	    v.wait_ge(s.dve, n.dve + 6)
32	    v.tensor_scalar(sb["scale"][:, 0:32].rearrange("p (h t) -> p h t", h=2), sb["odd"][:, :, :16], mv[:, 3:4], None, ALU.mult).then_inc(s.dve, 1)
33	    warm.idle(k, 10)
34	    nc.tensor.wait_ge(s.dve, n.dve + 7)
35	    for q in range(4):
36	        t = nc.tensor.matmul(k.ps[:, 1, 32 * q : 32 * q + 32], lhsT=y1[:, 128 * q : 128 * q + 128], rhs=sb["scale"][:, 0:32], start=True, stop=True)
37	    t.then_inc(s.pe, 1)
38	    nc.scalar.wait_ge(s.pe, n.pe + 1)
39	    nc.scalar.copy(sb["lh"][:].rearrange("p (h q) t -> p q h t", h=2), k.ps[:, 1, 0:128].rearrange("p (q h t) -> p q h t", q=4, h=2)).then_inc(s.act, 1)
40	    nc.gpsimd.wait_ge(s.act, n.act + 1)
41	    exchange.gather(k, sb["lhall"][:].rearrange("p r k t -> p r (k t)"), sb["lh"][:].rearrange("p k t -> p (k t)"), s.lh, "R p f -> S p R f")
42	    return n._replace(pe=n.pe + 1, act=n.act + 1, dve=n.dve + 7, gp=n.gp + 1, tx=n.tx + 1)
~~~

The report puts the racing read in gate_up.py line 11, on vector, with a wait for s.lh 16 as its last one. Which engines apply gcol there, with which counts, and where could a wait for the dve count of gain stand?

~~~text
$ cat -n src/llama1b/gate_up.py | sed -n '1,45p'
1	from src.common.sems import RING
2	from src.common.shapes import ACT, ALU, CORES, KT
3	from src.llama1b import config as cfg
4	def run(k, n):
5	    nc, sb, s = k.nc, k.sb, k.s
6	    for half, (engine, sem) in enumerate(((nc.vector, s.dve), (nc.gpsimd, s.gp))):
7	        engine.wait_ge(s.lh, 16)
8	        g = sb["gcol"][:, 8 * half : 8 * half + 8].unsqueeze(1).unsqueeze(3).broadcast_to([128, CORES, KT, 16])
9	        if half:
10	            engine.wait_ge(s.dve, n.dve)
11	        engine.tensor_tensor(sb[f"lh{half}"][:], sb["lhall"][:], g, ALU.mult).then_inc(sem, 1)
12	    slots = lambda t: t.rearrange("p r (i j) -> p i r j", i=2)
13	    for m in range(8):
14	        for up in range(2):
15	            acc = k.ps[:, 3 + 2 * (m % 2) + up, 0:128]
16	            if m == 0:
17	                for load in range(cfg.UP if up else cfg.GATE, (cfg.UP if up else cfg.GATE) + 4):
18	                    nc.tensor.wait_ge(s.load[load % RING], 16 * (load // RING + 1))
19	            if m >= 2 and not up:
20	                nc.tensor.wait_ge(s.dve, n.dve + m)
21	            for kk in range(16):
22	                if m == 0 and not up and kk % 8 == 0:
23	                    nc.tensor.wait_ge(*((s.gp, n.gp + 1) if kk else (s.dve, n.dve + 1)))
24	                t = nc.tensor.matmul(acc.rearrange("p (i r j) -> p i r j", i=2, r=8), lhsT=sb["l_wup" if up else "l_wgate"][:, kk, 128 * m : 128 * m + 128],
25	                                     rhs=slots(sb[f"lh{kk // 8}"][:, :, kk % 8, :]), start=kk == 0, stop=kk == 15)
26	            t.then_inc(s.pe, 1)
27	        gate, up_acc = (k.ps[:, 3 + 2 * (m % 2) + up, 0:128] for up in range(2))
28	        nc.scalar.wait_ge(s.pe, n.pe + 2 * m + 1)
29	        if m >= 2:
30	            nc.scalar.wait_ge(s.dve, n.dve + m)
31	        nc.scalar.activation(sb["sl"][:, m % 2, :], gate, ACT.Silu).then_inc(s.act, 1)
32	        nc.vector.wait_ge(s.pe, n.pe + 2 * m + 2)
33	        nc.vector.wait_ge(s.act, n.act + m + 1)
34	        nc.vector.tensor_tensor(sb["hidT"][:, m, :], up_acc, sb["sl"][:, m % 2, :], ALU.mult).then_inc(s.dve, 1)
35	    return n._replace(pe=n.pe + 16, act=n.act + 8, dve=n.dve + 9, gp=n.gp + 1)
~~~

The swap takes run out from between gain and gate_up.run and leaves outputs.send there. Which engines does send in src/common/outputs.py use, and does any wait there cover the last vector count of gain?

~~~text
$ cat -n src/common/outputs.py | sed -n '1,30p'
1	from src.common import exchange
2	from src.common.shapes import HALF, J, NT
3	def send(k, n, y, full, arrived):
4	    sb = k.sb
5	    for i in range(NT):
6	        for h in range(2):
7	            at = 64 * h + J * i
8	            exchange.gather(k, sb[full][:, i, HALF * h : HALF * h + HALF], sb[y][at : at + J, :], arrived, "R j c -> S (R j) c")
9	    return n._replace(tx=n.tx + 6)
~~~

In norm.py gain ends with the gcol copy and no vector wait; in gate_up.py lines 9-10 give the wait on n.dve to the second half alone, which is gpsimd; outputs.send holds no vector wait. Does the same wait for the vector half cure this race, and does the rest of llama1b pass behind it?

The message names gcol, written by vector in norm.py line 10 as its instruction 115 and read by vector in gate_up.py line 11 while synchronized only through 114. Before, gain ran ahead of run, so the vector waits of run, such as line 31 of norm.py, passed the count of that copy before gate_up. The change calls l_norm.run first and gain second in src/schedule.py, and outputs.send, which follows, has no vector wait. In gate_up.py the wait for n.dve at lines 9-10 stands under "if half", so gpsimd waits for it and vector does not. Although both run on vector, the report counts the read as synchronized only through 114, so it takes the copy and the read as unordered.

~~~diff
--- a/src/llama1b/gate_up.py
+++ b/src/llama1b/gate_up.py
@@ -6,8 +6,7 @@
     for half, (engine, sem) in enumerate(((nc.vector, s.dve), (nc.gpsimd, s.gp))):
         engine.wait_ge(s.lh, 16)
         g = sb["gcol"][:, 8 * half : 8 * half + 8].unsqueeze(1).unsqueeze(3).broadcast_to([128, CORES, KT, 16])
-        if half:
-            engine.wait_ge(s.dve, n.dve)
+        engine.wait_ge(s.dve, n.dve)
         engine.tensor_tensor(sb[f"lh{half}"][:], sb["lhall"][:], g, ALU.mult).then_inc(sem, 1)
     slots = lambda t: t.rearrange("p r (i j) -> p i r j", i=2)
     for m in range(8):
~~~

Vector now waits for n.dve, the count that the gcol copy raises, before it multiplies by gcol, so this race should go. The count is reached by an earlier instruction of vector, so no cycle arises. The check will likely pass; a later race in llama1b remains possible.

~~~text
tile_stack_vitl_musicgen_llama1b.py: 40 modules, 1148 lines
Relative error of output 0 in the simulator: 3.889e-03
Relative error of output 1 in the simulator: 6.346e-03
Relative error of output 2 in the simulator: 7.635e-03
1 passed
~~~

The fix was run again with one part left out at a time (lines of the changed kernel):
- src/llama1b/gate_up.py:9: needed; without it: E   concourse.bass_interp.WorkerRaceCondition: Worker process crashed during simulation: 1 (exit code 1), 2 (exit code 1), 5 (exit code 1), 6 (exit code 1), 7 (exit code 1), 8 (exit code 1)
- src/musicgen/norm_in.py:6: needed; without it: E   concourse.bass_interp.WorkerRaceCondition: Worker process crashed during simulation: 1 (exit code 1), 3 (exit code 1), 4 (exit code 1), 5 (exit code 1), 6 (exit code 1), 7 (exit code 1), 8 (exit c

## Why

The change issues musicgen's vector loads on nc.sync after w[15:19]; norm_rows.py reads shift1 on the tensor engine, while the wait on s.vec[VEC] stood on vector. The first run reported a RaceCondition there; a tensor wait for 16*9 in norm_in.py ended that report. That nc.sync's later lap waits had covered shift1 before is inferred, not isolated by the runs. The second run reported gcol: with gain after l_norm.run, run's vector waits no longer follow the gcol copy, and gate_up.py gave the n.dve wait to gpsimd, not vector. With both patches the check passed; leaving out either wait brought WorkerRaceCondition back.

The first try mended shift1 alone; the swap of norm and gain, left open in the verdict, raced too.

In these runs both reads raced after the change had moved their writes later, and held once the reading engine itself waited on the write's count.

Read before the verdict: src/common/norm_rows.py:1-60, src/musicgen/norm_in.py:1-20, src/common/stream.py:1-40, src/common/section.py:1-30, docs/trainium-docs/engines/05-dma-engines.md:129-146.
